# Will this change to a Trainium2 kernel pass its check?

The kernel runs 3 model parts in a row (beit, dsv2, gptneo) on the 8 cores of one Trainium2 chip. It is written with Tile and Bass and kept as a source tree under src/, which a build step joins into one file. The check builds it, runs it in the instruction-level simulator with the race detector on, and compares the outputs with a reference. The source before the change passes.

## The change

~~~diff
--- a/src/dsv2/attention.py
+++ b/src/dsv2/attention.py
@@ -3,46 +3,56 @@
 from src.common.section import Section
 from src.common.types import ALU, BF, F32
 from src.dsv2.config import L, ROPE, SET, T, TILE, TILES, VDIM
-def run(k, d, i, h):
-    nc, s, c = k.nc, Section(k, f"dsv2 attention {i} {h}"), k.consts
-    scores = [k.arena.ps(("score", "gemm")[h], [TILE, T], bank=n) for n in range(TILES)]
-    turns = [k.arena.ps("tr", [TILE, 4, TILE], BF, bank=n) for n in range(TILES)]
-    out = k.arena.ps(("mix", "stat")[h], [128, 2, SET], bank=0)
-    p, pT, total = d.probs()
-    low = k.arena.small(f"low2{h}", [TILE, TILES], F32)
-    slot = [(h * TILES + t) % 3 for t in range(TILES)]
-    rope, dims = slice(h * ROPE, (h + 1) * ROPE), slice(h * VDIM, (h + 1) * VDIM)
-    def tile(t):
-        g, ps, w, wT = i * TILES + t, scores[t], p[slot[t]], pT[slot[t]]
-        new, seen, width = slice(g * TILE, (g + 1) * TILE), slice(0, (g + 1) * TILE), (g + 1) * TILE
-        def score():
-            nc.tensor.matmul(ps[:, seen], d.q[:, h, new], d.kn[:, h, seen], start=True, stop=False)
-            nc.tensor.matmul(ps[:, new], c.ident[0:TILE, 0:TILE], c.causal[0:TILE, 0:TILE], start=False, stop=False)
-            return nc.tensor.matmul(ps[:, seen], d.qrot[rope, new], d.kvC[rope, L, seen], start=False, stop=True)
-        def turn():
-            for r in range(g + 1):
-                inst = nc.tensor.transpose(turns[t][:, r, :], w[:, r * TILE:(r + 1) * TILE], c.ident[0:TILE, 0:TILE])
-            return inst
-        def product():
-            cols = slice(t * TILE, (t + 1) * TILE)
-            for part, left in ((1, None), (0, d.v2)):
+class Head:
+    def __init__(self, k, d, i, h):
+        self.k, self.d, self.i, self.h = k, d, i, h
+        self.tiles = [i * TILES + t for t in range(TILES)]
+        self.slots = [h * TILES + t for t in range(TILES)]
+    def weights(self):
+        k, d, h, nc, c = self.k, self.d, self.h, self.k.nc, self.k.consts
+        s = Section(k, f"dsv2 weights {self.i} {h}")
+        scores = [k.arena.ps("score", [TILE, T], bank=n) for n in range(TILES)]
+        self.p, self.pT, self.total = d.probs(h)
+        low = k.arena.small(f"low2{h}", [TILE, TILES], F32)
+        rope = slice(h * ROPE, (h + 1) * ROPE)
+        for t, g in enumerate(self.tiles):
+            ps, w = scores[t], self.p[self.slots[t]]
+            new, seen = slice(g * TILE, (g + 1) * TILE), slice(0, (g + 1) * TILE)
+            def score(ps=ps, new=new, seen=seen):
+                nc.tensor.matmul(ps[:, seen], d.q[:, h, new], d.kn[:, h, seen], start=True, stop=False)
+                nc.tensor.matmul(ps[:, new], c.ident[0:TILE, 0:TILE], c.causal[0:TILE, 0:TILE], start=False, stop=False)
+                return nc.tensor.matmul(ps[:, seen], d.qrot[rope, new], d.kvC[rope, L, seen], start=False, stop=True)
+            a = s.pe([ps, d.q, d.kn, d.qrot, d.kvC, c.ident, c.causal], score)
+            b = s.dve([ps, low], lambda ps=ps, seen=seen, t=t: softmax.row_max(k, ps[:, seen], low[:, t:t + 1]), [a])
+            s.act([ps, w, low], lambda ps=ps, w=w, seen=seen, t=t: softmax.exp_rows(k, w[:, seen], ps[:, seen], low[:, t:t + 1]), [b])
+        s.run()
+    def turns(self):
+        k, nc, c = self.k, self.k.nc, self.k.consts
+        s, tr, free = Section(k, f"dsv2 turns {self.i} {self.h}"), k.arena.ps("tr", [TILE, 4, TILE], BF, bank=0), []
+        for t, g in enumerate(self.tiles):
+            w, wT = self.p[self.slots[t]], self.pT[self.slots[t]]
+            def turn(w=w, g=g):
                 for r in range(g + 1):
-                    lhsT = c.ones[0:TILE, :] if left is None else left[:, r, dims]
-                    inst = nc.tensor.matmul(out[:, part, cols], lhsT, wT[:, r, :], start=r == 0, stop=r == g)
-            return inst
-        a = s.pe([ps, d.q, d.kn, d.qrot, d.kvC, c.ident, c.causal], score)
-        b = s.dve([ps, low], lambda: softmax.row_max(k, ps[:, seen], low[:, t:t + 1]), [a])
-        e = s.act([ps, w, low], lambda: softmax.exp_rows(k, w[:, 0:width], ps[:, seen], low[:, t:t + 1]), [b])
-        yield
-        f = s.pe([turns[t], w, c.ident], turn, [e])
-        engine = ("vector", "scalar")[t]
-        v = s.on(engine, [turns[t], wT], lambda: evacuate(getattr(nc, engine), wT[:, 0:g + 1, :], turns[t][:, 0:g + 1, :], nc), [f])
-        yield
-        yield s.pe([out, c.ones, d.v2, wT], product, [v])
-    tiles = [tile(t) for t in range(TILES)]
-    for _ in range(3):
-        last = [next(one) for one in tiles]
-    inverse = softmax.invert(k, s, total[:], total, out[:, 1, :], out, [last[-1]])
-    s.dve([out, total, d.mix2[i]], lambda: nc.vector.tensor_tensor(d.mix2[i][:, h, :], out[:, 0, :], total[:], ALU.mult), [inverse])
-    s.run()
+                    inst = nc.tensor.transpose(tr[:, r, :], w[:, r * TILE:(r + 1) * TILE], c.ident[0:TILE, 0:TILE])
+                return inst
+            full = s.pe([tr, w, c.ident], turn, free)
+            engine = ("vector", "scalar")[t % 2]
+            free = [s.on(engine, [tr, wT], lambda e=engine, wT=wT, g=g: evacuate(getattr(nc, e), wT[:, 0:g + 1, :], tr[:, 0:g + 1, :], nc), [full])]
+        s.run()
+    def products(self):
+        k, d, h, nc, c = self.k, self.d, self.h, self.k.nc, self.k.consts
+        s, out, total = Section(k, f"dsv2 products {self.i} {h}"), k.arena.ps(("mix", "stat")[h], [128, 2, SET], bank=0), self.total
+        dims = slice(h * VDIM, (h + 1) * VDIM)
+        for t, g in enumerate(self.tiles):
+            wT, cols = self.pT[self.slots[t]], slice(t * TILE, (t + 1) * TILE)
+            def product(wT=wT, cols=cols, g=g):
+                for part in (1, 0):
+                    for r in range(g + 1):
+                        lhsT = c.ones[0:TILE, :] if part else d.v2[:, r, dims]
+                        inst = nc.tensor.matmul(out[:, part, cols], lhsT, wT[:, r, :], start=r == 0, stop=r == g)
+                return inst
+            last = s.pe([out, c.ones, d.v2, wT], product)
+        inverse = softmax.invert(k, s, total[:], total, out[:, 1, :], out, [last])
+        s.dve([out, total, d.mix2[self.i]], lambda: nc.vector.tensor_tensor(d.mix2[self.i][:, h, :], out[:, 0, :], total[:], ALU.mult), [inverse])
+        s.run()
 
--- a/src/dsv2/moe_up.py
+++ b/src/dsv2/moe_up.py
@@ -17,38 +17,39 @@
     if tile == whole:
         return [(0, 128, True, 0)]
     return [(0, MIXED[0], False, whole * 128), (MIXED[0], MIXED[1], True, SHARED - MIXED[1])]
-def run(k, d, i, tiles, before=None, after=None, idle=0):
+FOUR = (("score", 0), ("gemm", 0), ("score", 1), ("gemm", 1))
+THREE = (("gemm", 0), ("gemm", 1), ("tr", 1))
+def run(k, d, i, tiles, banks=FOUR, before=None, after=None, idle=0):
     nc, s = k.nc, Section(k, f"dsv2 moe up {i} {tiles[0]}")
-    gates, ups = ([k.arena.ps(g, [128, SET], bank=n) for n in range(2)] for g in ("score", "gemm"))
-    sg, done, of_set = d.silu(), {}, slice(i * SET, (i + 1) * SET)
-    tickets = lambda *names: [done[n] for n in names if n in done]
+    turn = [k.arena.ps(group, [128, SET], bank=n) for group, n in banks]
+    free = [None] * len(banks)
+    sg, of_set, used_by = d.silu(), slice(i * SET, (i + 1) * SET), {}
     if before:
         s.uncounted("scalar", lambda: nc.scalar.preload_act_table(before))
-    warm(k, s, gates[0], d.h3[i][:].rearrange("p n i -> p (n i)"), d.h3[i], idle)
-    def product(tile, which):
+    warm(k, s, turn[0], d.h3[i][:].rearrange("p n i -> p (n i)"), d.h3[i], idle)
+    def product(tile, which, at):
         expert, shared = ((d.wg, d.wsg), (d.wu, d.wsu))[which]
         weights = [shared if is_shared else expert for _, _, is_shared, _ in rows_of(tile)]
-        ps = (gates, ups)[which][tile % 2]
+        ps = turn[at]
         def emit():
             for row, rows, is_shared, col in rows_of(tile):
                 w = shared if is_shared else expert
                 out = ps[row:row + rows].rearrange("p (r i) -> p r i", i=OWN)
                 inst = chain(nc, out, [(w[:, n // J, n % J, col:col + rows], d.h3R[i][:, :, n, :]) for n in range(N)])
             return inst
-        done["ps", tile, which] = s.pe([ps, *weights, d.h3R[i]], emit, tickets(("free", tile - 2, which)))
-    def activate(tile):
+        return s.pe([ps, *weights, d.h3R[i]], emit, [free[at]] if free[at] else [])
+    for n, tile in enumerate(tiles):
         used = sum(rows for _, rows, _, _ in rows_of(tile))
-        act, gate, up = sg[tile % 3][0:used, :], gates[tile % 2], ups[tile % 2]
-        done["free", tile, 0] = s.act([sg[tile % 3], gate], lambda: nc.scalar.activation(act, gate[0:used, :], ACT.Silu), tickets(("ps", tile, 0), ("free", tile - 3, 1)))
-        before = tickets(("free", tile, 0))
+        g, u = 2 * n % len(banks), (2 * n + 1) % len(banks)
+        act, gate, up = sg[tile % 3][0:used, :], turn[g], turn[u]
+        full = [product(tile, 0, g), product(tile, 1, u)]
+        earlier = [used_by[tile - 3]] if tile - 3 in used_by else []
+        free[g] = s.act([sg[tile % 3], gate], lambda a=act, p=gate, r=used: nc.scalar.activation(a, p[0:r, :], ACT.Silu), [full[0], *earlier])
+        ready = [free[g]]
         if rows_of(tile) != rows_of(EXPERT // 128):
             weight = d.gB if tile < EXPERT // 128 else d.gM
-            before = [s.dve([sg[tile % 3], weight], lambda: nc.vector.tensor_tensor(act, act, weight[0:used, of_set], ALU.mult), before)]
-        done["free", tile, 1] = s.dve([sg[tile % 3], up, d.hid2[i]], lambda: nc.vector.tensor_tensor(d.hid2[i][0:used, tile, :], up[0:used, :], act, ALU.mult), [*before, *tickets(("ps", tile, 1))])
-    for tile in tiles:
-        product(tile, 0)
-        product(tile, 1)
-        activate(tile)
+            ready = [s.dve([sg[tile % 3], weight], lambda a=act, w=weight, r=used: nc.vector.tensor_tensor(a, a, w[0:r, of_set], ALU.mult), ready)]
+        free[u] = used_by[tile] = s.dve([sg[tile % 3], up, d.hid2[i]], lambda a=act, p=up, r=used, t=tile: nc.vector.tensor_tensor(d.hid2[i][0:r, t, :], p[0:r, :], a, ALU.mult), [full[1], *ready])
     if after:
         s.uncounted("scalar", lambda: nc.scalar.preload_act_table_set(after))
     s.run()
--- a/src/dsv2/plan.py
+++ b/src/dsv2/plan.py
@@ -55,13 +55,14 @@
         self.kn = sb("act", 8 * KB, [P, HEADS, T], BF, "kn")
         self.mix2 = self.pair("act", 9 * KB + 512, [P, HEADS, SET], BF, "mix2")
         self.qr = self.pair("act", 11 * KB, [P, SET], BF, "qr")
-        self.qt = sb("w_a", 36 * KB, [P, 2, SET], F32, "qt")
-    def probs(self):
-        p = [self.sb("act", 26 * KB + 512 + 768 * i, [TILE, T], BF, f"p2{i}") for i in range(3)]
-        pT = [self.sb("act", 28 * KB + 768 + 768 * i, [TILE, SETS * TILES, TILE], BF, f"pT2{i}") for i in range(3)]
-        return p, pT, self.sb("act", 31 * KB, [P, SET], F32, "total2")
+        self.qt = sb("w_a", 37 * KB, [P, SET], F32, "qt")
+    def probs(self, h):
+        slots = [h * TILES + t for t in range(TILES)]
+        p = {s: self.sb("w_a", 2 * KB + 768 * s, [TILE, T], BF, f"p2{s}") for s in slots}
+        pT = {s: self.sb("w_a", 22 * KB + 768 * s, [TILE, SETS * TILES, TILE], BF, f"pT2{s}") for s in slots}
+        return p, pT, self.sb("w_a", 5 * KB, [P, SET], F32, "total2")
     def merge(self):
-        self.part5R = self.pair("w_a", 24 * KB, [P, CORES, N, OWN], BF, "part5R")
+        self.part5R = self.pair("w_a", 25 * KB, [P, CORES, N, OWN], BF, "part5R")
         self.h3R = self.pair("act", 12 * KB, [P, CORES, N, OWN], BF, "h3R")
         self.part5 = [self.sb("act", at, [P, CORES, N, OWN], BF, f"part5{i}") for i, at in enumerate((40 * KB + 768, 32 * KB + 768))]
         self.x3 = [self.sb("act", at, [P, N, OWN], F32, f"x3{i}") for i, at in enumerate((24 * KB, 38 * KB + 768))]
@@ -74,14 +75,14 @@
     def moe(self):
         sb = self.sb
         self.hid2 = self.pair("act", 0, [P, HTILES, SET], BF, "hid2")
-        self.grow = sb("act", 6 * KB + 768, [1, T], BF, "grow")
-        self.gB = sb("act", 7 * KB + 512, [P, T], BF, "gB")
-        self.gM = sb("act", 8 * KB + 256, [P, T], BF, "gM")
+        self.grow = sb("act", 28 * KB, [1, T], BF, "grow")
+        self.gB = sb("act", 28 * KB + 768, [P, T], BF, "gB")
+        self.gM = sb("act", 29 * KB + 512, [P, T], BF, "gM")
         self.lastp = sb("act", 9 * KB, [P, N, LAST], BF, "lastp")
         self.xl = sb("act", 9 * KB + 512, [P, N, LAST], BF, "xl")
         self.xlR = sb("w_a", 32 * KB, [P, CORES, N, LAST], BF, "xlR")
     def silu(self):
-        return [self.sb("act", 5 * KB + 512 + 384 * i, [P, SET], BF, f"sg{i}") for i in range(3)]
+        return [self.sb("act", 30 * KB + 256 + 384 * i, [P, SET], BF, f"sg{i}") for i in range(3)]
     def down(self):
         sb = self.sb
         self.part7 = [sb("act", at, [P, CORES, N, OWN], BF, f"part7{i}") for i, at in enumerate((32 * KB + 768, 26 * KB + 512))]
--- a/src/dsv2/query.py
+++ b/src/dsv2/query.py
@@ -14,7 +14,7 @@
     nc, cols = k.nc, slice(i * SET, (i + 1) * SET)
     swapped = k.arena.ps("gemm", [128, SET])
     nc.tensor.matmul(swapped[:], k.consts.swap[:], d.qr[i][:], start=True, stop=True)
-    nc.vector.tensor_tensor(d.qt[:, 0, :], d.qr[i][:], d.cos[:, cols], ALU.mult)
-    nc.vector.tensor_tensor(d.qt[:, 1, :], swapped[:], d.sin[:, cols], ALU.mult)
-    nc.vector.tensor_tensor(d.qrot[:, cols], d.qt[:, 0, :], d.qt[:, 1, :], ALU.add)
+    nc.vector.tensor_tensor(d.qrot[:, cols], d.qr[i][:], d.cos[:, cols], ALU.mult)
+    nc.vector.tensor_tensor(d.qt[:], swapped[:], d.sin[:, cols], ALU.mult)
+    nc.vector.tensor_tensor(d.qrot[:, cols], d.qrot[:, cols], d.qt[:], ALU.add)
 
--- a/src/gptneo/keys.py
+++ b/src/gptneo/keys.py
@@ -1,9 +1,8 @@
-from src.gptneo.config import B, HEADS
 from src.common.types import BF
 BATCH = 8
-def turn(k, g):
+def turn(k, g, batches):
     nc = k.nc
-    for i in range(B * HEADS // BATCH):
+    for i in batches:
         ps = k.arena.ps("tr", [128, BATCH, 128], BF)
         for n in range(BATCH):
             nc.tensor.transpose(ps[:, n, :], g.k_past[:, i * BATCH + n, :], k.consts.ident[:])
--- a/src/schedule.py
+++ b/src/schedule.py
@@ -39,8 +39,8 @@
         begin(k, b, d, g)
         beit_heads(k, b, d)
         beit_merged(k, b, d)
-        entry(k, b, d)
-        middle(k, b, d)
+        later = entry(k, b, d)
+        middle(k, b, d, *later)
         experts(k, b, d, g)
         tail(k, d, g)
 def stay_warm(k, rhs, count):
@@ -82,20 +82,21 @@
 def beit_merged(k, b, d):
     b.middle()
     b.boxes()
+    stay_warm(k, b.bias[:, 0, 0:512], 8)
     with k.exchange.open(*(t[:] for t in b.h2R)) as boxes:
         beit_prologue.turn_own(k, b)
         beit_merge.prepare(k, b)
         beit_weights.fold_up(k, b)
-        dsv2_fold.weights(k, d, False, range(4))
-        stay_warm(k, b.mix[:].rearrange("p s i -> p (s i)"), 4)
-        ps = [beit_merge.project(k, b, i) for i in range(2)]
-        norms = [beit_ffn.norm(k, b, i, boxes[i]) for i in range(2)]
-        beit_merge.add(k, b, 0, ps[0])
-        next(norms[0])
-        beit_merge.add(k, b, 1, ps[1])
-        next(norms[0])
-        next(norms[1])
-        finish(norms[0])
+        stay_warm(k, b.mix[:].rearrange("p s i -> p (s i)"), 5)
+        norms = []
+        for i in range(2):
+            ps = beit_merge.project(k, b, i)
+            norms.append(beit_ffn.norm(k, b, i, boxes[i]))
+            beit_merge.add(k, b, i, ps)
+            next(norms[i])
+            next(norms[i])
+            if i:
+                finish(norms[0])
         finish(norms[1])
 def entry(k, b, d):
     b.ffn()
@@ -106,88 +107,103 @@
         beit_close.prepare(k, b)
         k.order.landed("h2", b.h2R[1][:])
         stream_experts(k, d, 1, after="h2")
+        dsv2_fold.weights(k, d, False, range(0, 4))
         dsv2_fold.tables(k, d)
-        dsv2_fold.weights(k, d, False, range(4, 8))
-        beit_ffn.up(k, b, 0, before=ACT.Gelu_apprx_tanh, idle=10)
-        dsv2_fold.weights(k, d, True, range(4))
+        beit_ffn.up(k, b, 0, before=ACT.Gelu_apprx_tanh, idle=8)
         beit_ffn.down(k, b, 0, range(8))
         beit_ffn.send(b, 0, p0)
-        dsv2_fold.weights(k, d, True, range(4, 8))
+        dsv2_fold.weights(k, d, False, range(4, 8))
         beit_ffn.up(k, b, 1, after=EXP_LN)
+        k.order.landed("part", b.partR[0][:])
+        stream_experts(k, d, 2, after="part")
         dsv2_enter.residual(d, b.y0T)
         beit_close.reduce(k, b, 0)
         first = dsv2_enter.run(k, d, 0, n0)
         next(first)
         beit_ffn.down(k, b, 1, range(0, 2))
         finish(first)
+        dsv2_fold.weights(k, d, True, range(0, 4))
         beit_ffn.down(k, b, 1, range(2, 4))
         latents = dsv2_latent.run(k, d, 0, kv0)
         next(latents)
         beit_ffn.down(k, b, 1, range(4, 6))
         next(latents)
         finish(latents)
+        dsv2_fold.weights(k, d, True, range(4, 8))
         beit_ffn.down(k, b, 1, range(6, 8))
         beit_ffn.send(b, 1, p1)
-        k.order.landed("part", b.partR[0][:])
-        stream_experts(k, d, 2, after="part")
-        d.heads()
+    return n1, kv1
+def middle(k, b, d, n1, kv1):
+    d.heads()
+    d.merge()
+    d.norm()
+    b.rows()
+    heads = [[dsv2_attention.Head(k, d, i, h) for h in range(2)] for i in range(2)]
+    with k.exchange.open(*(t[:] for t in (*d.part5R, *d.h3R))) as (p0, p1, h0, h1):
         stay_warm(k, d.n[0][:].rearrange("p j i -> p (j i)"), 10)
         dsv2_query.run(k, d, 0)
+        dsv2_query.rotate(k, d, 0)
+        k.order.landed("kv", d.kvR[0][:])
+        stream_experts(k, d, 3, after="kv")
+        dsv2_latent.unpack(k, d, 0)
+        dsv2_lift.keys(k, d, 0)
+        dsv2_lift.values(k, d, 0)
+        for head in heads[0]:
+            head.weights()
+            head.turns()
+            head.products()
+        dsv2_merge.project(k, d, 0, p0)
         beit_close.reduce(k, b, 1)
         second = dsv2_enter.run(k, d, 1, n1)
         next(second)
-        dsv2_query.rotate(k, d, 0)
-        dsv2_latent.unpack(k, d, 0)
-        dsv2_lift.keys(k, d, 0)
+        beit_close.rows(k, b, 0)
         finish(second)
-        dsv2_lift.values(k, d, 0)
         latents = dsv2_latent.run(k, d, 1, kv1)
         next(latents)
-        dsv2_attention.run(k, d, 0, 0)
+        beit_close.rows(k, b, 1)
         next(latents)
         finish(latents)
-        dsv2_attention.run(k, d, 0, 1)
-    k.order.landed("kv", d.kvR[0][:])
-    stream_experts(k, d, 1, after="kv")
-def middle(k, b, d):
-    d.merge()
-    d.norm()
-    with k.exchange.open(*(t[:] for t in (*d.part5R, *d.h3R))) as (p0, p1, h0, h1):
-        dsv2_merge.project(k, d, 0, p0)
-        b.rows()
-        beit_close.rows(k, b, 0)
-        beit_close.rows(k, b, 1)
+        stay_warm(k, d.n[1][:].rearrange("p j i -> p (j i)"), 6)
+        dsv2_merge.reduce(k, d, 0)
+        k.order.landed("part5", d.part5R[0][:])
+        stream_experts(k, d, 2, after="part5")
+        first = dsv2_moe_norm.run(k, d, 0, h0)
+        next(first)
         dsv2_query.run(k, d, 1)
+        finish(first)
         dsv2_query.rotate(k, d, 1)
         dsv2_latent.unpack(k, d, 1)
         dsv2_lift.keys(k, d, 1)
-        dsv2_merge.reduce(k, d, 0)
-        first = dsv2_moe_norm.run(k, d, 0, h0)
-        next(first)
         dsv2_lift.values(k, d, 1)
-        finish(first)
-        k.order.landed("part5", d.part5R[0][:])
-        stream_experts(k, d, 2, after="part5")
-        dsv2_attention.run(k, d, 1, 0)
-        dsv2_attention.run(k, d, 1, 1)
-        dsv2_merge.project(k, d, 1, p1)
-        k.order.landed("h3", d.h3R[0][:])
-        stream_experts(k, d, 4, after="h3")
         d.moe()
         dsv2_moe_up.spread_gates(k, d)
-        dsv2_moe_up.run(k, d, 0, range(0, 3), before=ACT.Silu)
+        k.order.landed("h3", d.h3R[0][:])
+        stream_experts(k, d, 2, after="h3")
+        d.down_weights()
+        dsv2_weights.down(k, d, after="h3")
+        one, two = heads[1]
+        one.weights()
+        two.weights()
+        dsv2_moe_up.run(k, d, 0, range(0, 1), banks=dsv2_moe_up.THREE, before=ACT.Silu)
+        one.turns()
+        two.turns()
+        dsv2_moe_up.run(k, d, 0, range(1, 2), banks=dsv2_moe_up.THREE, after=EXP_LN)
+        one.products()
+        two.products()
+        dsv2_moe_up.run(k, d, 0, range(2, 3), banks=dsv2_moe_up.THREE, before=ACT.Silu)
+        dsv2_merge.project(k, d, 1, p1)
+        dsv2_moe_up.run(k, d, 0, range(3, 6))
         dsv2_merge.reduce(k, d, 1)
         second = dsv2_moe_norm.run(k, d, 1, h1)
         next(second)
-        dsv2_moe_up.run(k, d, 0, range(3, 4), after=EXP_LN)
+        dsv2_moe_up.run(k, d, 0, range(6, 7), after=EXP_LN)
         next(second)
         finish(second)
-        dsv2_moe_up.run(k, d, 0, range(4, 7), before=ACT.Silu)
 def experts(k, b, d, g):
-    d.down_weights()
     g.weights()
+    d.down()
+    dsv2_moe_down.run(k, d, 0, range(0, 8))
     k.order.landed("h3b", d.h3R[1][:])
-    dsv2_weights.down(k, d, after="h3b")
     gptneo_weights.past(k, g, after="h3b")
     gptneo_weights.main(k, g, after="h3b")
     rows = [beit_close.landing(k, i) for i in range(2)]
@@ -196,9 +212,8 @@
         for i in range(2):
             beit_close.send(b, i, y0[i])
         beit_close.store(k, rows)
-        dsv2_moe_up.run(k, d, 1, range(7), after=EXP_LN)
+        dsv2_moe_up.run(k, d, 1, range(7), before=ACT.Silu, after=EXP_LN)
 def tail(k, d, g):
-    d.down()
     d.close()
     g.entry()
     g.heads()
@@ -208,31 +223,29 @@
         dsv2_moe_down.run(k, d, 1, range(16))
         dsv2_moe_down.send_last(k, d, last)
         dsv2_moe_down.send(d, 1, p1)
-        dsv2_moe_down.run(k, d, 0, range(0, 8))
+        dsv2_moe_down.run(k, d, 0, range(8, 16))
+        dsv2_moe_down.send(d, 0, p0)
         enter = gptneo_enter.run(k, g, d.lastR, d.xlR[:, 7])
         next(enter)
-        dsv2_moe_down.run(k, d, 0, range(8, 11))
+        gptneo_keys.turn(k, g, range(0, 2))
         next(enter)
-        dsv2_moe_down.run(k, d, 0, range(11, 13))
+        gptneo_keys.turn(k, g, range(2, 4))
         next(enter)
-        dsv2_moe_down.run(k, d, 0, range(13, 16))
-        dsv2_moe_down.send(d, 0, p0)
+        dsv2_close.reduce(k, d, 1)
         finish(enter)
-        gptneo_keys.turn(k, g)
         gptneo_close.prepare(k, g)
         gptneo_qkv.run(k, g)
+        dsv2_close.rows(k, d, 1)
+        dsv2_close.send(d, 1, y1b)
         gptneo_attention.scores(k, g)
         gptneo_attention.soft(k, g)
-        dsv2_close.reduce(k, d, 1)
+        dsv2_close.reduce(k, d, 0)
         gptneo_attention.mix(k, g)
+        dsv2_close.store(k, 1, rows[1])
+        dsv2_close.rows(k, d, 0)
+        dsv2_close.send(d, 0, y1a)
         gptneo_close.project(k, g, y2)
-        for i, box in ((1, y1b), (0, y1a)):
-            if i == 0:
-                dsv2_close.reduce(k, d, 0)
-            dsv2_close.rows(k, d, i)
-            dsv2_close.send(d, i, box)
         stay_warm(k, d.y1T[0][:].rearrange("p n i -> p (n i)"), 8)
         gptneo_close.store(k, g)
-        for i in (1, 0):
-            dsv2_close.store(k, i, rows[i])
+        dsv2_close.store(k, 0, rows[0])
 
~~~

## Review

The diff moves p2, pT2, total2, qt, part5R, grow, gB, gM and the silu tiles to new offsets in src/dsv2/plan.py. The question for this read is which other tiles the same file places at those byte offsets of w_a and act, and in which phase method each of them is made.

~~~text
$ cat -n src/dsv2/plan.py | sed -n '1,80p'
1	from src.common.arena import Places
2	from src.common.types import BF, CORES, F32, P
3	from src.dsv2.config import BLOCKS, EXPERT, HEADS, HTILES, J, L, LAST, N, NOPE, OWN, QDIM, SET, SETS, SHARED, T, TILE, TILES, VDIM
4	KB = 1024
5	class Plan(Places):
6	    def tables(self):
7	        sb = self.sb
8	        self.gains = self.small("gains", [P, 2, BLOCKS, J], BF)
9	        self.g_c = self.small("g_c", [P, L], BF)
10	        self.cos = self.small("cosT", [P, T], BF)
11	        self.sin = self.small("sinT", [P, T], BF)
12	        self.own_cos = sb("w_eff", 15 * KB, [P, SETS, OWN], BF, "own_cos")
13	        self.own_sin = sb("w_eff", 15 * KB + 128, [P, SETS, OWN], BF, "own_sin")
14	        self.staged = sb("w_moe", 44 * KB, [P, 2, T // P + SETS, 32], BF, "staged")
15	    def natural(self):
16	        return self.sb("w_moe", 45 * KB, [P, 2, P], BF, "natural", bufs=T // P + SETS)
17	    def raw(self):
18	        sb = self.sb
19	        self.wq_raw = sb("w_raw", 0, [P, BLOCKS, J, HEADS * QDIM], BF, "wq_raw")
20	        self.wkv_raw = sb("w_raw", 12 * KB, [P, BLOCKS, J, L * P + 64], BF, "wkv_raw")
21	    def attention_weights(self):
22	        sb = self.sb
23	        self.wq = sb("w_eff", 0, [P, J, HEADS * QDIM], BF, "wq")
24	        self.wkv = sb("w_eff", 6 * KB, [P, J, L * P + 64], BF, "wkv")
25	        self.wlift = sb("w_att", 0, [P, L, HEADS * (NOPE + VDIM)], BF, "wlift")
26	        self.wo2 = sb("w_att", 4 * KB, [P, HEADS, N * P], BF, "wo2")
27	    def moe_weights(self):
28	        sb = self.sb
29	        self.wg = sb("w_moe", 0, [P, BLOCKS, J, EXPERT], BF, "wg")
30	        self.wu = sb("w_moe", 22 * KB, [P, BLOCKS, J, EXPERT], BF, "wu")
31	        self.wsg = sb("w_moe", 44 * KB, [P, BLOCKS, J, SHARED], BF, "wsg")
32	        self.wsu = sb("w_moe", 49 * KB + 512, [P, BLOCKS, J, SHARED], BF, "wsu")
33	    def down_weights(self):
34	        self.wd = self.sb("w_raw", 0, [P, HTILES, N * P], BF, "wd")
35	    def boxes(self):
36	        self.nR = self.pair("w_a", 14 * KB, [P, CORES, J, OWN], BF, "nR")
37	        self.kvR = [self.sb("w_a", at, [P, CORES, L + 1, OWN], BF, f"kvR{i}") for i, at in enumerate((20 * KB, 0))]
38	    def entry(self):
39	        sb, at = self.sb, 47 * KB
40	        self.sq2 = sb("act", at, [P, J, OWN], BF, "sq2", bufs=1)
41	        self.rstd2 = sb("act", at + 384, [P, OWN], F32, "rstd2")
42	        self.n = self.pair("act", at + 512, [P, J, OWN], BF, "n")
43	        self.lsq = sb("act", at + 1280, [P, L, OWN], BF, "lsq")
44	        self.lrstd = sb("act", at + 1536, [P, OWN], F32, "lrstd")
45	        self.lt = sb("act", at + 1664, [P, L, OWN], F32, "lt")
46	        self.kr = sb("act", at + 2048, [64, OWN], BF, "kr")
47	        self.krt = sb("act", at + 2112, [P, 2, OWN], F32, "krt")
48	        self.kv = self.pair("act", at + 2304, [P, L + 1, OWN], BF, "kv")
49	    def heads(self):
50	        sb = self.sb
51	        self.kvC = sb("act", 0, [P, L + 1, T], BF, "kvC")
52	        self.v2 = sb("act", 3 * KB + 768, [TILE, SETS * TILES, HEADS * VDIM], BF, "v2")
53	        self.q = sb("act", 5 * KB + 768, [P, HEADS, T], BF, "q")
54	        self.qrot = sb("act", 7 * KB + 256, [P, T], BF, "qrot")
55	        self.kn = sb("act", 8 * KB, [P, HEADS, T], BF, "kn")
56	        self.mix2 = self.pair("act", 9 * KB + 512, [P, HEADS, SET], BF, "mix2")
57	        self.qr = self.pair("act", 11 * KB, [P, SET], BF, "qr")
58	        self.qt = sb("w_a", 36 * KB, [P, 2, SET], F32, "qt")
59	    def probs(self):
60	        p = [self.sb("act", 26 * KB + 512 + 768 * i, [TILE, T], BF, f"p2{i}") for i in range(3)]
61	        pT = [self.sb("act", 28 * KB + 768 + 768 * i, [TILE, SETS * TILES, TILE], BF, f"pT2{i}") for i in range(3)]
62	        return p, pT, self.sb("act", 31 * KB, [P, SET], F32, "total2")
63	    def merge(self):
64	        self.part5R = self.pair("w_a", 24 * KB, [P, CORES, N, OWN], BF, "part5R")
65	        self.h3R = self.pair("act", 12 * KB, [P, CORES, N, OWN], BF, "h3R")
66	        self.part5 = [self.sb("act", at, [P, CORES, N, OWN], BF, f"part5{i}") for i, at in enumerate((40 * KB + 768, 32 * KB + 768))]
67	        self.x3 = [self.sb("act", at, [P, N, OWN], F32, f"x3{i}") for i, at in enumerate((24 * KB, 38 * KB + 768))]
68	    def norm(self):
69	        sb = self.sb
70	        self.sq3 = sb("act", 25 * KB + 512, [P, N, OWN], BF, "sq3")
71	        self.rstd3 = sb("act", 26 * KB + 256, [P, OWN], F32, "rstd3")
72	        self.xg = sb("act", 47 * KB, [P, N, OWN], F32, "xg")
73	        self.h3 = self.pair("act", 48 * KB + 512, [P, N, OWN], BF, "h3")
74	    def moe(self):
75	        sb = self.sb
76	        self.hid2 = self.pair("act", 0, [P, HTILES, SET], BF, "hid2")
77	        self.grow = sb("act", 6 * KB + 768, [1, T], BF, "grow")
78	        self.gB = sb("act", 7 * KB + 512, [P, T], BF, "gB")
79	        self.gM = sb("act", 8 * KB + 256, [P, T], BF, "gM")
80	        self.lastp = sb("act", 9 * KB, [P, N, LAST], BF, "lastp")
~~~

Lines 36 to 79 gave the offsets, except those of the silu tiles, and also show norm placing xg at act 47 KB and h3 at 48.5 KB, where entry places n, lsq and kv; the diff calls norm before the second dsv2_enter. The file imports Places from src.common.arena, so the question is how that file places tiles and what releases an overlapped one.

~~~text
$ grep -rnE '.*' src/common/arena.py
1:from contextlib import ExitStack
2:import concourse.bass as bass
3:from src.common.types import F32
4:KB = 1024
5:BANK = 2 * KB
6:REGIONS = {
7:    "const": (0, 6 * KB),
8:    "w_a": (6 * KB, 38 * KB),
9:    "w_raw": (44 * KB, 30 * KB),
10:    "w_eff": (74 * KB, 16 * KB),
11:    "w_att": (90 * KB, 12 * KB),
12:    "w_moe": (102 * KB, 55 * KB),
13:    "act": (157 * KB, 50 * KB),
14:}
15:BANKS = {"tr": (0, 2), "score": (2, 2), "gemm": (4, 2), "mix": (6, 1), "stat": (7, 1)}
16:class Arena:
17:    def __init__(self, tc):
18:        self.tc = tc
19:        self.stack = ExitStack()
20:        self.places, self.cursor = {}, 0
21:    def __enter__(self):
22:        self.sbuf = self.stack.enter_context(self.tc.tile_pool(name="arena", bufs=1))
23:        self.psum = self.stack.enter_context(self.tc.tile_pool(name="banks", bufs=1, space=bass.MemoryType.PSUM))
24:        return self
25:    def __exit__(self, *exc):
26:        return self.stack.__exit__(*exc)
27:    def sb(self, region, at, shape, dtype, name, bufs=1):
28:        start, size = REGIONS[region]
29:        width = width_of(shape, dtype)
30:        assert at % 32 == 0 and at + width * bufs <= size, (region, name, at, width, bufs, size)
31:        return self.sbuf.tile(list(shape), dtype, offset=start + at, bufs=bufs, tag=f"{name}@{start + at}", name=name)
32:    def small(self, name, shape, dtype, bufs=1):
33:        if name not in self.places:
34:            self.places[name] = self.cursor
35:            self.cursor += width_of(shape, dtype) * bufs
36:        return self.sb("const", self.places[name], shape, dtype, name, bufs)
37:    def ps(self, group, shape, dtype=F32, bank=None, bufs=None, name="ps"):
38:        first, count = BANKS[group]
39:        if bank is not None:
40:            first, count = first + bank, 1
(52 lines in all)
~~~

Line 31 of the arena passes offset=start+at to a tile pool, and the printed lines add no waits. The question for this grep is where lib/concourse handles tiles with an explicit offset that overlap, and what it does to the older tile.

~~~text
$ grep -rnE 'overlap|evict|already released|released tile|implicit_release' lib/concourse
(library or docs, not printed)
~~~

The lines seen of the grep named no place in lib/concourse that decides what a tile pool does with overlapping explicit offsets, so that question stays open. This grep asks whether the pages under docs/ state how a tile with an offset, which src/common/arena.py line 31 creates, is ordered against older tiles at the same bytes, and when a tile is released.

~~~text
$ grep -rnE 'offset=|same bytes|releas|lifetime|share.*(bytes|address)' docs
(library or docs, not printed)
~~~

The grep in docs/ pointed to docs/trainium-docs/programming-models/02-tile.md lines 48 to 65 on overlapping offsets, including the wait of a tile's first write for older overlapping tiles, and a deadlock stop when a single instruction writes a tile that shares bytes with a different tile it reads. This read asks for the full rule and for what happens to an overwritten tile.

~~~text
$ cat -n docs/trainium-docs/programming-models/02-tile.md | sed -n '48,90p'
(library or docs, not printed)
~~~

Line 48 showed that Tile holds back the first write of a tile placed by offset for the last use of older tiles written where it lies, and line 62 that the compile stops with a deadlock message when a single instruction writes a tile that shares bytes with a different tile it reads; an older tile used after a younger overlapping write is likely a deadlock too. Open hazards are w_a and act interleaving, released PSUM banks, queue order and total2. The diff moves beit_close.reduce(1), a reader of b.partR, behind w_a attention writes: which tiles does src place in w_a or act?

~~~text
$ grep -rnE '(sb|pair)\("(w_a|act)"|(sb|pair)\(region|"w_a"|for i, at in enumerate' src
src/gptneo/plan.py:10:        self.wqkv = sb("w_a", 0, [P, 3, N, HEADS * HEAD], BF, "wqkv3")
src/gptneo/plan.py:11:        self.wo = sb("w_a", 24 * KB, [P, HEADS, N * P], BF, "wo3")
src/gptneo/plan.py:17:        self.x32 = sb("act", 47 * KB, [P, N, B], F32, "x32")
src/gptneo/plan.py:18:        self.c = sb("act", 48 * KB, [P, N, B], F32, "c3")
src/gptneo/plan.py:19:        self.x = sb("act", 49 * KB, [P, N, B], BF, "x3b")
src/gptneo/plan.py:20:        self.sq = sb("act", 49 * KB + 512, [P, N, B], BF, "sq33")
src/gptneo/plan.py:21:        self.hT = sb("act", 45 * KB, [P, N, B], BF, "hT3")
src/gptneo/plan.py:22:        self.rstd = sb("act", 45 * KB + 512, [P, B], F32, "rstd33")
src/gptneo/plan.py:25:        self.q32 = sb("act", at, [P, HEADS, B], F32, "q32")
src/gptneo/plan.py:26:        self.q = sb("act", at + 128, [P, HEADS, B], BF, "q3")
src/gptneo/plan.py:27:        self.prod = sb("act", at + 192, [P, PAIRS], F32, "prod")
src/gptneo/plan.py:28:        self.v = sb("act", at + 320, [P, PAIRS], F32, "v3")
src/gptneo/plan.py:29:        self.sT = sb("act", at + 448, [P, PAIRS], F32, "sT")
src/gptneo/plan.py:30:        self.pT = sb("act", at + 576, [P, PAIRS], BF, "pT3")
src/gptneo/plan.py:31:        self.pv = sb("act", at + 640, [P, PAIRS], F32, "pv")
src/gptneo/plan.py:32:        self.mix = sb("act", at + 768, [P, HEADS, B], BF, "mix3")
src/gptneo/plan.py:34:        self.s = sb("act", at, [PAIRS, PAST + 1], F32, "s3")
src/gptneo/plan.py:35:        self.p = sb("act", at + 544, [PAIRS, PAST + 1], BF, "p3")
src/gptneo/plan.py:36:        self.pn = sb("act", at + 832, [PAIRS, P], BF, "pn")
src/gptneo/plan.py:37:        self.small3 = sb("act", at + 1088, [PAIRS, 4], F32, "small3")
src/gptneo/plan.py:40:        self.part = sb("act", 6 * KB + 768, [P, N * B], BF, "part9")
src/gptneo/plan.py:41:        self.yT = sb("act", 7 * KB + 256, [P, N, B], BF, "y2T")
src/common/arena.py:8:    "w_a": (6 * KB, 38 * KB),
src/beit/plan.py:8:        self.wqkv = sb("w_a", 0, [P, 3, J, P], BF, "wqkv")
src/beit/plan.py:9:        self.wo = sb("w_a", 6 * KB, [P, CORES, J * P], BF, "wo")
src/beit/plan.py:10:        self.wup = sb("w_a", 22 * KB, [P, J, HID], BF, "wup")
src/beit/plan.py:11:        self.wdown = sb("w_a", 30 * KB, [P, M, J * P], BF, "wdown")
src/beit/plan.py:20:        self.x = [sb("act", 2 * KB * i, [P, J * P], BF, f"x{i}") for i in range(TILES)]
src/beit/plan.py:21:        self.hn = [sb("act", 8 * KB + 2 * KB * i, [P, J * P], BF, f"hn{i}") for i in range(TILES)]
src/beit/plan.py:22:        self.hT = sb("act", 16 * KB, [P, J, T], BF, "hT")
src/beit/plan.py:24:        self.xoT = sb("act", 47 * KB, [P, J, OWN], F32, "xoT")
src/beit/plan.py:27:        self.qT = sb("act", 24 * KB, [P, T], BF, "qT")
src/beit/plan.py:28:        self.kT = sb("act", 25 * KB, [P, T], BF, "kT")
src/beit/plan.py:29:        self.bias = sb("act", 27 * KB, [P, HEADS, 896], BF, "bias")
src/beit/plan.py:30:        self.v = sb("act", 33 * KB + 512, [P, TILES, HEADS, P], BF, "v")
src/beit/plan.py:31:        self.raw_bias = sb("act", 37 * KB, [P, HEADS, 896], BF, "raw_bias")
src/beit/plan.py:32:        self.mix = sb("act", 45 * KB, [P, CORES, OWN], BF, "mix")
src/beit/plan.py:33:        self.mixR = sb("act", 46 * KB, [P, CORES, OWN], BF, "mixR")
src/beit/plan.py:36:        s = [sb("act", (16 + 2 * i) * KB, [P, T], F32, f"s{i}") for i in range(3)]
src/beit/plan.py:37:        p = [sb("act", 30 * KB + 512 + KB * i, [P, T], BF, f"p{i}") for i in range(3)]
(88 lines in all)
~~~

The cut grep shows beit wqkv at w_a 0, wo at 6 KB, wup at 22 KB, wdown at 30 KB, but not h2R, partR or the tiles of b.rows; the changed middle mixes beit_close.reduce and beit_close.rows with attention. This read of src/beit/plan.py from line 33 asks where those lie and whether they meet p2, pT2, part5R or the moved silu and gate tiles.

~~~text
$ cat -n src/beit/plan.py | sed -n '33,85p'
33	        self.mixR = sb("act", 46 * KB, [P, CORES, OWN], BF, "mixR")
34	    def score(self):
35	        sb = self.sb
36	        s = [sb("act", (16 + 2 * i) * KB, [P, T], F32, f"s{i}") for i in range(3)]
37	        p = [sb("act", 30 * KB + 512 + KB * i, [P, T], BF, f"p{i}") for i in range(3)]
38	        sums = sb("act", 22 * KB, [P, T], F32, "sums")
39	        return s, p, self.small("low", [P, HEADS * TILES], F32), sums
40	    def turned(self):
41	        return [self.sb("act", (37 + 4 * h) * KB, [P, TILES, T], BF, f"pT{h}") for h in range(HEADS)]
42	    def middle(self):
43	        self.x1 = self.sets("act", 24 * KB, lambda n: [P, J, n], F32, "x1")
44	        self.c = self.sets("act", 26 * KB, lambda n: [P, J, n], F32, "c")
45	        self.x1b = self.sets("act", 28 * KB, lambda n: [P, J, n], BF, "x1b")
46	        self.sq = self.sets("act", 29 * KB, lambda n: [P, J, n], BF, "sq")
47	        self.h2 = self.sets("act", 30 * KB, lambda n: [P, J, n], BF, "h2")
48	        self.rstd = self.sets("act", 31 * KB, lambda n: [P, n], F32, "rstd")
49	    def boxes(self):
50	        self.h2R = self.sets("act", 0, lambda n: [P, CORES, J, n], BF, "h2R")
51	        self.partR = self.sets("w_a", 6 * KB, lambda n: [P, CORES, J, n], BF, "partR")
52	    def ffn(self):
53	        self.hid = self.sets("act", 8 * KB, lambda n: [P, M, CORES, n], BF, "hid")
54	        self.part = self.sets("act", 32 * KB + 768, lambda n: [P, CORES, J, n], BF, "part")
55	    def close(self):
56	        self.y0T = self.sets("act", 31 * KB + 768, lambda n: [P, J, n], BF, "y0T")
57	    def rows(self):
58	        places = (("w_raw", 28 * KB), ("w_a", 6 * KB))
59	        self.y0n = [self.sb(*places[i], [n, J * P], BF, f"y0n{i}") for i, (_, n) in enumerate(SETS)]
60	    def sets(self, region, at, shape, dtype, name):
61	        tiles = []
62	        for i, (_, n) in enumerate(SETS):
63	            tiles.append(self.sb(region, at, shape(n), dtype, f"{name}{i}"))
64	            at += self.width(shape(n), dtype)
65	        return tiles
~~~

Lines 49 to 59 put partR at w_a 6 KB and y0n1 on partR, while p2, total2 and pT2 lie at 2, 5 and 22 KB; likely disjoint. Entry now returns n1 and kv1, which are sent after its exchange scope has ended and another is opened. Which semaphores, handshakes and closing steps does the exchange have?

~~~text
$ grep -rnE '.*' src/common/exchange.py
1:from contextlib import contextmanager
2:GROUPS = [list(range(8))]
3:class Box:
4:    def __init__(self, cc, dst, landed):
5:        self.cc, self.dst, self.landed = cc, dst, landed
6:    def gather(self, src, pattern):
7:        self._send(src, repeat=pattern)
8:    def scatter(self, src, pattern):
9:        self._send(src, rearrange=pattern)
10:    def _send(self, src, **form):
11:        inc = self.cc.remote_dma_broadcast_einops(self.dst, src, remote_sem=self.landed, **form)
12:        self.cc.wait_inc(self.landed, inc, acquire=[self.dst])
13:class Exchange:
14:    def __init__(self, k):
15:        self.k, self.turn = k, 0
16:    @contextmanager
17:    def open(self, *dsts):
18:        self.turn ^= 1
19:        with self.k.tc.collective(replica_groups=GROUPS, shared_outs=list(dsts), sems=len(dsts), stream=f"lane{self.turn}") as cc:
20:            yield [Box(cc, dst, landed) for dst, landed in zip(dsts, cc.sems)]
~~~

Lines 13 to 20 of the exchange show one tc.collective per scope on stream lane0 or lane1 in turn, and line 5 shows Box keeping its cc; in the diff n1 and kv1 are sent after their collective has ended. This grep asks where the libraries state what the end of a collective does and whether its stream and semaphores may be used later.

~~~text
$ grep -rnE 'def collective\b|def collective\(|class .*Collective|def remote_dma_broadcast_einops|def wait_inc|after (the|its|this) (collective|`?with)|collective.*(closed|exited|ended|is over|has exited)' lib/concourse
(library or docs, not printed)
~~~

The grep pointed to lib/concourse/tile.py lines 603, 917, 2266 and 2316; line 917 is a comparison with the current or the just closed collective. This read from line 896 asks which collective may still issue a remote DMA, since n1 and kv1 are to be sent while the middle's own collective is open.

~~~text
$ cat -n lib/concourse/tile.py | sed -n '896,975p'
(library or docs, not printed)
~~~

Lines 916 to 919 restrict settled() alone; the visible start of remote_dma_broadcast_einops, lines 952 to 975, shows no such test, so late sending stays open. This read of the same file at line 2266, from the earlier grep, asks what collective does on entry and on exit, and when a slot or stream of a closed one is reused.

~~~text
$ cat -n lib/concourse/tile.py | sed -n '2266,2345p'
(library or docs, not printed)
~~~

Lines 2284, 2315 to 2322 and 2337 show that nesting is refused, that the exit deallocates the collective, and that slots come from a ring; they do not show what a late send meets. This read continues the docstring and allocation of lib/concourse/tile.py from line 2345: do a closed collective's slots and stream accept later sends?

~~~text
$ cat -n lib/concourse/tile.py | sed -n '2345,2424p'
(library or docs, not printed)
~~~

The comment in line 2414 of lib/concourse/tile.py answers the question: the sends and waits that end a body can come after its block, but not after the next ready signal. Line 2413 takes the token from the replica groups, the stream and a barrier semaphore, so n1 and kv1 are likely allowed while the other lane is open. The forecast asks whether the unread fold order and tail tiles leave the check passing.

## Verdict

1. The change moves attention tiles into w_a, splits attention into three phases, mixes moe_up into them and sends n1 and kv1 after their collective.
2. By 02-tile.md line 48, Tile holds back the first write of a tile placed by offset for the last use of older tiles written where it lies. The fault looked for here is an interleaved use.
3. In w_a, p2 begins at 2 KB and total2 at 5 KB, below partR at 6 KB. pT2 begins at 22 KB and its four 768-byte slots end at 25 KB, where part5R begins. The overlapping wup and wdown were used in entry.
4. In act, the first hid2 tile lies on kvC, which scores use before moe_up. The products use v2, from 3 KB + 768. Gate and silu tiles begin at 28 KB, over beit x1b, sq, h2 and rstd, which are likely finished.
5. Both heads make total2 early, but one.products precedes two.products, so likely no cycle results.
6. In moe_up, free and used_by carry the bank and sg waits; turns reuse tr bank 0 behind free.
7. The late sends weigh most. The comment in lib/concourse/tile.py line 2414 lets them come before the next ready signal, and line 2413 takes the token from the replica groups, the stream and a barrier semaphore. Lanes alternate in exchange.py line 18, and middle uses the other lane.
8. Open: the weights meant by dsv2_fold's True argument, of which range(0, 4) now follows finish(first) and range(4, 8) the first latents, and the tail's close tiles. Both are likely sound.

Forecast: passes.

## The check

~~~text
tile_stack_beit_dsv2_gptneo.py: 45 modules, 1649 lines
Relative error of output 0 in the simulator: 3.499e-03
Relative error of output 1 in the simulator: 6.289e-03
Relative error of output 2 in the simulator: 6.782e-03
1 passed
~~~

## What the pass rests on

The check passed with relative errors of at most 6.782e-03, so the forecast held. The new turns phase puts both tiles of a head into tr bank 0 and passes free as the wait of the second tile's transposes. This read of src/common/section.py asks whether a section orders its instructions by those tickets or also by the listed tiles.

~~~text
$ cat -n src/common/section.py | sed -n '1,80p'
1	ENGINES = ("tensor", "scalar", "vector")
2	class Section:
3	    def __init__(self, k, name):
4	        self.k, self.name = k, name
5	        self.ops, self.count = [], dict.fromkeys(ENGINES, 0)
6	        self.last = {}
7	    def pe(self, tiles, fn, after=()):
8	        return self._add("tensor", tiles, fn, after)
9	    def act(self, tiles, fn, after=()):
10	        return self._add("scalar", tiles, fn, after)
11	    def dve(self, tiles, fn, after=()):
12	        return self._add("vector", tiles, fn, after)
13	    def on(self, engine, tiles, fn, after=()):
14	        return self._add(engine, tiles, fn, after)
15	    def uncounted(self, engine, fn):
16	        self.ops.append((engine, fn, None))
17	    def _add(self, engine, tiles, fn, after):
18	        self.count[engine] += 1
19	        ticket = (engine, self.count[engine])
20	        for t in tiles:
21	            self.last.setdefault(id(t), (t, {}))[1][engine] = ticket[1]
22	        self.ops.append((engine, fn, tuple(after)))
23	        return ticket
24	    def run(self):
25	        nc, sems = self.k.nc, self.k.section_sems
26	        done = {(sems[e], n): [] for e, n in self.count.items() if n}
27	        for tile, counts in self.last.values():
28	            for engine, n in counts.items():
29	                done.setdefault((sems[engine], n), []).append(tile)
30	        seen = {e: dict.fromkeys(ENGINES, 0) for e in ENGINES}
31	        with self.k.tc.tile_critical(name=self.name, done=done) as section:
32	            for engine, fn, after in self.ops:
33	                if after is None:
34	                    fn()
35	                    continue
36	                for other, n in after:
37	                    if seen[engine][other] < n:
38	                        getattr(nc, engine).wait_ge(sems[other], n)
39	                        seen[engine][other] = n
40	                fn().then_inc(sems[engine], 1)
41	        return section
42	def open_semaphores(k):
43	    return {e: k.tc.alloc_semaphore(f"section_{e}") for e in ENGINES}
44	def pipeline(k, name, steps, banks):
45	    s, free = Section(k, name), [None] * len(banks)
46	    for i, (reads, chain, engine, tiles, evacuate) in enumerate(steps):
47	        bank, b = banks[i % len(banks)], i % len(banks)
48	        full = s.pe([bank, *reads], lambda c=chain, p=bank: c(p), after=[free[b]] if free[b] else [])
49	        free[b] = s.on(engine, [bank, *tiles], lambda e=evacuate, p=bank: e(p), after=[full])
50	    return s.run()
~~~

Lines 36 to 40 of section.py answer the question: inside a section an engine waits for the tickets in an instruction's after list. Lines 27 to 31 put the listed tiles into done, which goes to tile_critical. The ticket free is therefore what protects the single tr bank that replaced two banks. What does the check report once it is taken away?

The old code gave each tile of a head its own tr bank; the new Head.turns uses bank 0 for both. The ticket free, passed to s.pe, makes the second tile's transposes on the tensor engine wait until the vector engine has copied the first tile from that bank into pT2. Without it, section.py emits no wait between that read and the second write of the same PSUM bytes, so the race detector should report a data race between the vector copy and the transposes.

~~~diff
--- a/src/dsv2/attention.py
+++ b/src/dsv2/attention.py
@@ -35,7 +35,7 @@
                 for r in range(g + 1):
                     inst = nc.tensor.transpose(tr[:, r, :], w[:, r * TILE:(r + 1) * TILE], c.ident[0:TILE, 0:TILE])
                 return inst
-            full = s.pe([tr, w, c.ident], turn, free)
+            full = s.pe([tr, w, c.ident], turn)
             engine = ("vector", "scalar")[t % 2]
             free = [s.on(engine, [tr, wT], lambda e=engine, wT=wT, g=g: evacuate(getattr(nc, e), wT[:, 0:g + 1, :], tr[:, 0:g + 1, :], nc), [full])]
         s.run()
~~~

The build succeeds, and the run stops with a data race, a RaceCondition on the tr PSUM tile between the vector copy of the first tile and the tensor engine's transposes of the second, in section dsv2 turns 0 0.

~~~text
tile_stack_beit_dsv2_gptneo.py: 45 modules, 1649 lines
E   concourse.bass_interp.WorkerRaceCondition: Worker process crashed during simulation: 3 (exit code 1)
E   Worker 3 raised bass_rust.PsumBankConflict: PSUM bank conflict (core 2): PE WRITE(ps_1589) and the earlier DVE READ(ps_1589) both use PSUM bank 0, partitions 0-31, and nothing orders them: the earlier instruction is DVE instruction #155 and engine PE is only synchronized with DVE instructions through #154. Two engines may not access one 2048-byte PSUM bank within the same 32-partition quadrant at the same time, reads included and whether or not their bytes overlap (here partitions 0-95 on DVE and 0-95 on PE): the bank is one single-ported RAM per partition and the hardware does not arbitrate. On trn2 the NEFF runs to completion and NRT reports TRAINIUM_NC_ERROR_TYPE_PSUM_COLLISION (NRT_EXEC_COMPLETED_WITH_ERR, code 1004), a colliding read can return corrupted data and a colliding Activation or DVE write is mostly dropped; measured for every pairing of a PE write, an Activation read or write and a DVE read or write in one block, clean across quadrants and across banks. Order the two with a semaphore wait, or put them on different banks. (neuron-cc's scheduler fences such pairs, in
E   Prior Instruction I-1594 : DVE TensorCopy wait:S[section_vector]>=30 out=[dt.bfloat16@pT20_1563_set:[[384, 96], [1, 96]]] in=[dt.bfloat16@ps_1589_set:[[384, 96], [1, 96]]]  update:S[section_vector]++1 layer=timed_kernel
E   Current Instruction I-1595 :  PE Matmult wait:S[section_scalar]>=32 out=[dt.bfloat16@ps_1589_set:[[384, 96], [1, 96]]] in=[dt.bfloat16@ident_151_set:[[128, 96], [1, 96]], dt.bfloat16@p21_1562_set:[[384, 96], [1, 96]]] start_tensor_calc=True stop_tensor_calc=True is_transpose=True tile_size=(128, 128) tile_position=(0, 0)  layer=timed_kernel
E   Prior READ AP: PhysicalAccessPattern(ap=[[384, 96], [1, 96]], offset=0, dtype=dt.bfloat16, dynamic_ap_info=None, memref='ps_1589', memsetref='ps_1589_set', shape_register=None, bass_ap=None)
E   Current WRITE AP: PhysicalAccessPattern(ap=[[384, 96], [1, 96]], offset=0, dtype=dt.bfloat16, dynamic_ap_info=None, memref='ps_1589', memsetref='ps_1589_set', shape_register=None, bass_ap=None)
E   Prior Instruction Traceback:
E     File "test_sim_stack_beit_dsv2_gptneo.py", line 1161, in test_tile_stack_beit_dsv2_gptneo
E       _rtest()
E     File "test_sim_stack_beit_dsv2_gptneo.py", line 867, in test_tile_stack_beit_dsv2_gptneo
E       _ret = tile_stack_beit_dsv2_gptneo_kernel(tc, ins, outs)
E     File "src/main.py:8, in tile_stack_beit_dsv2_gptneo_kernel
E       schedule__run(tc, ins, outs)
E     File "src/schedule.py:43, in schedule__run
E       schedule__middle(k, b, d, *later)
E     File "src/schedule.py:153, in schedule__middle
E       head.turns()
E     File "src/dsv2/attention.py:41, in turns
E       s.run()
E     File "src/common/section.py:40, in run
E       fn().then_inc(sems[engine], 1)
E     File "src/dsv2/attention.py:40, in <lambda>
E       free = [s.on(engine, [tr, wT], lambda e=engine, wT=wT, g=g: common_rows__evacuate(getattr(nc, e), wT[:, 0:g + 1, :], tr[:, 0:g + 1, :], nc), [full])]
E     File "src/common/rows.py:15, in common_rows__evacuate
E       return engine.copy(out, in_) if engine is nc.scalar else engine.tensor_copy(out, in_)
E   Current Instruction Traceback:
E     File "test_sim_stack_beit_dsv2_gptneo.py", line 1161, in test_tile_stack_beit_dsv2_gptneo
E       _rtest()
E     File "test_sim_stack_beit_dsv2_gptneo.py", line 867, in test_tile_stack_beit_dsv2_gptneo
E       _ret = tile_stack_beit_dsv2_gptneo_kernel(tc, ins, outs)
E     File "src/main.py:8, in tile_stack_beit_dsv2_gptneo_kernel
E       schedule__run(tc, ins, outs)
E     File "src/schedule.py:43, in schedule__run
E       schedule__middle(k, b, d, *later)
E     File "src/schedule.py:153, in schedule__middle
E       head.turns()
E     File "src/dsv2/attention.py:41, in turns
E       s.run()
E     File "src/common/section.py:40, in run
E       fn().then_inc(sems[engine], 1)
E     File "src/dsv2/attention.py:36, in turn
E       inst = nc.tensor.transpose(tr[:, r, :], w[:, r * dsv2_config__TILE:(r + 1) * dsv2_config__TILE], c.ident[0:dsv2_config__TILE, 0:dsv2_config__TILE])
1 failed
~~~

## Why

In src/dsv2/attention.py, Head.turns puts both tiles of a head into bank 0 of the tr group, and the ticket free makes the second tile's transposes on the tensor engine wait for the vector copy of the first into pT2. With that ticket the check passed; with it removed, worker 3 raised PsumBankConflict between DVE instruction #155, that copy, and a PE write to the same tile. The runs do not isolate the moved w_a and act offsets or the late n1 and kv1 sends.

The try foresaw the pair but named a RaceCondition; the error raised was PsumBankConflict on PSUM bank 0, partitions 0-31.

Across these versions, a head's two transposed tiles held with a bank each, or with one bank and a ticket from the first copy, and failed with one bank and no such ticket.

Read before the verdict: src/dsv2/plan.py:1-80, docs/trainium-docs/programming-models/02-tile.md:48-90, src/beit/plan.py:33-85, lib/concourse/tile.py:896-975, lib/concourse/tile.py:2266-2345, lib/concourse/tile.py:2345-2424.
